# Will this change to a Trainium2 kernel pass its check?

The kernel runs 3 model parts in a row (tinyllama, hgrn, minicpm2) on the 8 cores of one Trainium2 chip. It is written with Tile and Bass and kept as a source tree under src/, which a build step joins into one file. The check builds it, runs it in the instruction-level simulator with the race detector on, and compares the outputs with a reference. The source before the change passes.

## The change

~~~diff
--- a/src/common/rows.py
+++ b/src/common/rows.py
@@ -2,12 +2,12 @@
     src = w.rearrange("(k p) n -> p k n", p=p)
     return [(lambda t: t[:], src if cols is None else src[:, :, cols])]
 def paired(w, at, width, slab):
-    v = w.rearrange("(c r) n -> c r n", r=slab)
+    v = w.rearrange("(c r) n -> r c n", r=slab)
     whole = slab // 128
-    out = [(lambda t, b=b: t[:, 8 * b : 8 * b + 8, at : at + width], v.rearrange("c r n -> r c n")[128 * b : 128 * b + 128]) for b in range(whole)]
-    for c in range(8):
-        half, k = slice(64 * (c % 2), 64 * (c % 2) + 64), 8 * whole + c // 2
-        out.append((lambda t, half=half, k=k: t[half, k, at : at + width], v[c, 128 * whole : slab]))
+    out = [(lambda t, b=b: t[:, 8 * b : 8 * b + 8, at : at + width], v[128 * b : 128 * b + 128]) for b in range(whole)]
+    rest = v[128 * whole : slab].rearrange("r (c h) n -> r h c n", h=2)
+    for h in range(2):
+        out.append((lambda t, h=h: t[64 * h : 64 * h + 64, 8 * whole : 8 * whole + 4, at : at + width], rest[:, h]))
     return out
 def join_halves(cx, every, col, n, *after):
     v = every.rearrange("p (c h) f -> p c h f", h=2)
--- a/src/schedule.py
+++ b/src/schedule.py
@@ -16,8 +16,10 @@
         with cx.critical("prompt"):
             prompt(cx, t, h, m)
         with cx.critical("recurrence"):
-            recurrence(cx, t, h, m)
+            recurrence(cx, t, h)
         store_y0(cx, h)
+        with cx.critical("recurrence_feed_forward"):
+            recurrence_feed_forward(cx, h)
         with cx.critical("decode_attention"):
             decode_attention(cx, h, m)
         store_y1(cx, h)
@@ -36,7 +38,7 @@
     tl, hl, ml = t_weights.loads(cx, ti), h_weights.loads(hi), m_weights.loads(mi)
     t.x1all, t.y0T, h.mixed, h.x1all, h.parts, m.seen = {}, {}, {}, {}, {}, {}
     rotary = lambda: t_weights.rotary(cx, t.p)
-    cx.stream = Stream(cx, [*tl[:6], rotary, *tl[6:-1], gate(t.x1all, 1), tl[-1], *hl[:-1], gate(h.mixed, 1), hl[-1], gate(h.x1all, 2), *ml[:3], gate(m.seen, "x"), *ml[3:]])
+    cx.stream = Stream(cx, [*tl[:6], rotary, *tl[6:-1], gate(t.x1all, 1), tl[-1], *hl[:-1], gate(t.y0T, 0), hl[-1], *ml[:2], gate(h.mixed, 1), *ml[2:]])
     t.p = t_plan.plan(cx)
     h.p = h_plan.plan(cx, t.p)
     m.p = m_plan.plan(cx, h.p)
@@ -91,25 +93,27 @@
     step(t.ends[0])
     weave(outs[2], t.ends[0])
     run(t.ends[1])
-def recurrence(cx, t, h, m):
+def recurrence(cx, t, h):
     three = range(3)
     h.glu_done, h.trail_free = t.glu_done, [t.down[2]]
     h_gates.join_columns(cx, h)
-    gates, x1s, ins = ([f(cx, h, i) for i in three] for f in (h_gates.gates, h_output.finish, h_in.ffn_in))
+    gates, h.x1s = ([f(cx, h, i) for i in three] for f in (h_gates.gates, h_output.finish))
     part = cx.exchange.ends("part")
     run(gates[0])
     step(t.ends[2])
     weave(gates[1], t.ends[2])
     h.msg_free, h.flow_free = cx.exchange.ends("y0"), [t.y0[2]]
     run(h_output.output(cx, h, 0, 0, *part))
+    run(gates[2])
     run(h_output.output(cx, h, 1, 1, *part))
-    run(gates[2])
-    step(x1s[0])
-    weave(h_output.output(cx, h, 2, 0, *cx.exchange.ends("s0")), x1s[0])
-    step(x1s[1])
-    weave(ins[0], x1s[1])
-    step(x1s[2])
-    weave(h_out.ffn_out(cx, h, 0, 1, *cx.exchange.ends("s1")), x1s[2])
+    step(h.x1s[0])
+    weave(h_output.output(cx, h, 2, 0, *cx.exchange.ends("s0")), h.x1s[0])
+    run(h.x1s[1])
+    arrived(cx, h.p.y0all, h.y0all)
+def recurrence_feed_forward(cx, h):
+    ins = [h_in.ffn_in(cx, h, i) for i in range(3)]
+    weave(ins[0], pause(4), h.x1s[2])
+    run(h_out.ffn_out(cx, h, 0, 1, *cx.exchange.ends("s1")))
     run(ins[1])
     run(h_out.ffn_out(cx, h, 1, 0, *cx.exchange.ends("s2")))
     h_out.finish(cx, h, 0)
@@ -117,7 +121,6 @@
     h_out.send_rows(cx, h, 0)
     run(h_out.ffn_out(cx, h, 2, 1, *cx.exchange.ends("half0")))
     cx.stream.free("wd2", cx.pe.now())
-    arrived(cx, h.p.y0all, h.y0all)
 def decode_attention(cx, h, m):
     keys = m_cache.turn_keys(cx, m)
     for _ in range(5):
~~~

## Review

The diff changes the gates of the weight stream, splits recurrence in two and moves arrived to an earlier place in src/schedule.py. What does the start of the schedule look like before the change, and where do gate and weave stand?

~~~text
$ cat -n src/schedule.py | sed -n '1,80p'
1	from types import SimpleNamespace
2	from src.common.consts import Consts
3	from src.common.context import Context
4	from src.common.order import pause, run, step, weave
5	from src.common.pipes import warm
6	from src.common.stream import Gate, Stream
7	from src.common.vectors import Vectors, own_rows
8	from src.hgrn import ffn_in as h_in, ffn_out as h_out, gates as h_gates, output as h_output, plan as h_plan, weights as h_weights
9	from src.minicpm2 import cache as m_cache, entry as m_entry, ffn as m_ffn, output as m_output, plan as m_plan, project as m_project, scores as m_scores, values as m_values, weights as m_weights
10	from src.tinyllama.config import NEXT, NEXT_D
11	from src.tinyllama import attend as t_attend, entry as t_entry, ffn_in as t_in, ffn_out as t_out, output as t_output, plan as t_plan, project as t_project, weights as t_weights
12	def build(tc, ins, outs):
13	    cx = Context(tc, ins, outs)
14	    with cx.stack:
15	        t, h, m = states(cx)
16	        with cx.critical("prompt"):
17	            prompt(cx, t, h, m)
18	        with cx.critical("recurrence"):
19	            recurrence(cx, t, h, m)
20	        store_y0(cx, h)
21	        with cx.critical("decode_attention"):
22	            decode_attention(cx, h, m)
23	        store_y1(cx, h)
24	        with cx.critical("decode_feed_forward"):
25	            decode_feed_forward(cx, m)
26	        cx.nc.sync.dma_start(out=outs[2][:, :], in_=m.p.y2all[:].rearrange("p c n -> p (c n)"))
27	def states(cx):
28	    t, h, m = SimpleNamespace(), SimpleNamespace(), SimpleNamespace()
29	    ti, hi, mi = cx.inputs("tinyllama"), cx.inputs("hgrn"), cx.inputs("minicpm2")
30	    cx.consts = Consts(cx)
31	    names, pieces = own_rows(h_weights.vectors(hi) + m_weights.vectors(mi))
32	    t.vectors = h.vectors = m.vectors = Vectors(cx, "late", names, pieces, cx.nc.gpsimd)
33	    t.own = Vectors(cx, "own_g", ["g", "g+"], t_weights.own_pieces(cx, ti), cx.nc.gpsimd)
34	    t.gains = Vectors(cx, "gains", range(16), t_weights.gain_pieces(ti), cx.nc.scalar, step=4)
35	    gate = lambda d, i: Gate(lambda: d.get(i))
36	    tl, hl, ml = t_weights.loads(cx, ti), h_weights.loads(hi), m_weights.loads(mi)
37	    t.x1all, t.y0T, h.mixed, h.x1all, h.parts, m.seen = {}, {}, {}, {}, {}, {}
38	    rotary = lambda: t_weights.rotary(cx, t.p)
39	    cx.stream = Stream(cx, [*tl[:6], rotary, *tl[6:-1], gate(t.x1all, 1), tl[-1], *hl[:-1], gate(h.mixed, 1), hl[-1], gate(h.x1all, 2), *ml[:3], gate(m.seen, "x"), *ml[3:]])
40	    t.p = t_plan.plan(cx)
41	    h.p = h_plan.plan(cx, t.p)
42	    m.p = m_plan.plan(cx, h.p)
43	    for s, names in ((t, "r hT projected turned v qkT p_read pT_read attended mixT mixed x1 x1_turned hid parts down y0 y0all"), (h, "s x1 x1_turned hid y1 y1all")):
44	        for n in names.split():
45	            setattr(s, n, {})
46	    t.glu_done, t.next = None, h.p
47	    h.y0all, h.y0T, h.y0, h.trailed, h.done, h.gate_free = t.y0all, t.y0T, t.y0, [None, None], [None, None], [None, None]
48	    m.keys = {}
49	    return t, h, m
50	def prompt(cx, t, h, m):
51	    three = range(3)
52	    t.vectors.clear()
53	    cx.stream.advance()
54	    cx.consts.identity()
55	    t.gains.load()
56	    cx.consts.masks()
57	    cx.exchange.open()
58	    t.gains.turn()
59	    for i in three:
60	        t_entry.entry(cx, t, i)
61	    t_weights.shape_rotary(cx, t.p)
62	    t.own.load()
63	    t_weights.own_columns(cx, t.p)
64	    t.vectors.load(t.vectors.cleared)
65	    h_weights.bias(cx, h.p)
66	    m_weights.rotary(cx, m.p)
67	    projects, attends, outputs, x1s, ins, outs, t.ends = ([f(cx, t, i) for i in three] for f in (t_project.project, t_attend.attend, t_output.output, t_output.finish, t_in.ffn_in, t_out.ffn_out, t_out.finish))
68	    warm(cx, 8, t.p.hT[0][:, 0:4, :].rearrange("p k t -> p (k t)"), *t.hT[0])
69	    step(*projects[:2])
70	    run(projects[0])
71	    step(projects[2])
72	    run(projects[1])
73	    weave(attends[0], projects[2])
74	    step(attends[1], attends[1])
75	    run(outputs[0], attends[1])
76	    t.vectors.turn()
77	    t.own.turn()
78	    step(attends[2], attends[2])
79	    run(outputs[1])
80	    step(x1s[0])
~~~

The last hunks of the diff change the body of recurrence in src/schedule.py, and decode_attention follows it. Which steps run after the moved arrived?

~~~text
$ cat -n src/schedule.py | sed -n '80,159p'
80	    step(x1s[0])
81	    weave(attends[2], x1s[0])
82	    run(outputs[2])
83	    step(x1s[1])
84	    t_in.join_columns(cx, t)
85	    weave(ins[0], x1s[1], pause(5), x1s[2])
86	    run(ins[1])
87	    h_weights.forget_bias(cx, h)
88	    m_weights.shape_rotary(cx, m.p)
89	    run(ins[2])
90	    run(outs[0], outs[1])
91	    step(t.ends[0])
92	    weave(outs[2], t.ends[0])
93	    run(t.ends[1])
94	def recurrence(cx, t, h, m):
95	    three = range(3)
96	    h.glu_done, h.trail_free = t.glu_done, [t.down[2]]
97	    h_gates.join_columns(cx, h)
98	    gates, x1s, ins = ([f(cx, h, i) for i in three] for f in (h_gates.gates, h_output.finish, h_in.ffn_in))
99	    part = cx.exchange.ends("part")
100	    run(gates[0])
101	    step(t.ends[2])
102	    weave(gates[1], t.ends[2])
103	    h.msg_free, h.flow_free = cx.exchange.ends("y0"), [t.y0[2]]
104	    run(h_output.output(cx, h, 0, 0, *part))
105	    run(h_output.output(cx, h, 1, 1, *part))
106	    run(gates[2])
107	    step(x1s[0])
108	    weave(h_output.output(cx, h, 2, 0, *cx.exchange.ends("s0")), x1s[0])
109	    step(x1s[1])
110	    weave(ins[0], x1s[1])
111	    step(x1s[2])
112	    weave(h_out.ffn_out(cx, h, 0, 1, *cx.exchange.ends("s1")), x1s[2])
113	    run(ins[1])
114	    run(h_out.ffn_out(cx, h, 1, 0, *cx.exchange.ends("s2")))
115	    h_out.finish(cx, h, 0)
116	    run(ins[2])
117	    h_out.send_rows(cx, h, 0)
118	    run(h_out.ffn_out(cx, h, 2, 1, *cx.exchange.ends("half0")))
119	    cx.stream.free("wd2", cx.pe.now())
120	    arrived(cx, h.p.y0all, h.y0all)
121	def decode_attention(cx, h, m):
122	    keys = m_cache.turn_keys(cx, m)
123	    for _ in range(5):
124	        step(keys)
125	    h_out.finish(cx, h, 1)
126	    h_out.finish(cx, h, 2)
127	    m.y1, m.early_free, m.hidden_free = h.y1[2], [h.x1[2]], cx.pe.now()
128	    m_entry.entry(cx, m)
129	    m.seen["x"] = m.xall
130	    m_project.clear_queries(cx, m)
131	    run(keys)
132	    h_out.send_rows(cx, h, 1)
133	    h_out.send_rows(cx, h, 2)
134	    m_project.project(cx, m)
135	    m_scores.scores(cx, m)
136	    m_values.values(cx, m)
137	    arrived(cx, h.p.y1all, h.y1all)
138	def decode_feed_forward(cx, m):
139	    m_output.output(cx, m)
140	    m_ffn.ffn_in(cx, m)
141	    m_ffn.ffn_out(cx, m)
142	    cx.exchange.finish()
143	    arrived(cx, [m.p.y2all], {0: m.y2all})
144	def arrived(cx, tiles, marks):
145	    sp = cx.nc.sync
146	    cx.hold(sp, *marks.values())
147	    sp.clobber_nop([sp.lower_ap(t[:]) for t in tiles])
148	def store_y0(cx, h):
149	    nc, out = cx.nc, cx.outs[0]
150	    for i in range(3):
151	        rows = out[128 * i : 128 * i + 128, :]
152	        nc.sync.dma_start(out=rows[:, 0:NEXT_D].rearrange("t (c n) -> t c n", c=8), in_=h.p.y0all[i][:, :, 0:NEXT])
153	        nc.sync.dma_start(out=rows[:, NEXT_D:].rearrange("t (c n) -> t c n", c=8), in_=h.p.y0all[i][:, :, NEXT:])
154	def store_y1(cx, h):
155	    for i in range(3):
156	        cx.nc.sync.dma_start(out=cx.outs[1][128 * i : 128 * i + 128, :], in_=h.p.y1all[i][:].rearrange("p c n -> p (c n)"))
~~~

Those lines showed the schedule: the stream's gates at line 39, x1s[2] woven after ffn_in 0, and arrived last. Line 6 names src.common.stream, whose gates the diff moves. How does Stream advance, and when does a gate or a slot stop it?

~~~text
$ cat -n src/common/stream.py | sed -n '1,75p'
1	from src.common.order import Mark
2	class Load:
3	    def __init__(self, name, shape, pieces):
4	        self.name, self.shape, self.pieces = name, shape, pieces
5	        self.after, self.freed, self.mark, self.tile = [], None, None, None
6	    def bytes(self):
7	        n = 2
8	        for x in self.shape[1:]:
9	            n *= x
10	        return -(-n // 32) * 32
11	class Pad:
12	    def __init__(self, size):
13	        self.size = size
14	class Gate:
15	    def __init__(self, mark):
16	        self.mark = mark
17	class Stream:
18	    SEMS = 14
19	    def __init__(self, cx, loads):
20	        self.cx, self.queue = cx, [x for x in loads if not isinstance(x, Pad)]
21	        self.loads = {x.name: x for x in loads if isinstance(x, Load)}
22	        self.sems = [cx.tc.alloc_semaphore(f"stream{k}") for k in range(self.SEMS)]
23	        self.counts, self.sent = [0] * self.SEMS, 0
24	        size = cx.arena.end["ring"] - cx.arena.start["ring"]
25	        head, live = 0, []
26	        for x in loads:
27	            if isinstance(x, Pad):
28	                head += x.size
29	            if not isinstance(x, Load):
30	                continue
31	            if head + x.bytes() > size:
32	                head = 0
33	            lo, hi = head, head + x.bytes()
34	            x.after = [y for a, b, y in live if a < hi and lo < b]
35	            left = [(a, min(b, lo), y) for a, b, y in live if a < lo] + [(max(a, hi), b, y) for a, b, y in live if b > hi]
36	            live = left + [(lo, hi, x)]
37	            x.tile = cx.arena.tile("ring", x.name, x.shape, at=lo)
38	            head = hi
39	    def advance(self):
40	        cx, nc = self.cx, self.cx.nc
41	        while self.queue and self._may_go(self.queue[0]):
42	            x = self.queue.pop(0)
43	            if isinstance(x, Gate):
44	                cx.hold(nc.sync, x.mark())
45	                continue
46	            if callable(x):
47	                x()
48	                continue
49	            if not x.pieces:
50	                x.mark = [m for y in x.after for m in y.freed]
51	                continue
52	            k = self.sent % self.SEMS
53	            self.sent += 1
54	            if self.counts[k]:
55	                cx.hold(nc.sync, Mark(self.sems[k], self.counts[k]))
56	            for y in x.after:
57	                cx.hold(nc.sync, *y.freed)
58	            for part, source in x.pieces:
59	                source = source(nc.sync) if callable(source) else source
60	                nc.sync.dma_start(out=part(x.tile), in_=source).then_inc(self.sems[k], 16)
61	                self.counts[k] += 16
62	            x.mark = Mark(self.sems[k], self.counts[k])
63	    def _may_go(self, x):
64	        return x.mark() is not None if isinstance(x, Gate) else callable(x) or all(y.freed is not None for y in x.after)
65	    def get(self, name):
66	        self.advance()
67	        x = self.loads[name]
68	        assert x.mark is not None, f"{name} has not been sent for"
69	        return x.tile, x.mark
70	    def free(self, name, *marks):
71	        self.loads[name].freed = marks
72	        self.advance()
~~~

Line 36 of src/schedule.py takes hl from h_weights.loads, and the diff's gate(t.y0T, 0) stands before the last of them. Which loads are in hl, and which use paired, whose pieces the diff regroups?

~~~text
$ cat -n src/hgrn/weights.py | sed -n '1,50p'
1	from src.common.order import Mark
2	from src.common.rows import paired, plain
3	from src.common.stream import Load
4	from src.common.types import ALU
5	from src.hgrn.config import D, FF, HALF, OWN
6	def loads(ins):
7	    yuf = [x for j, n in enumerate(("w_y", "w_u", "w_f")) for x in paired(ins[n], OWN * j, OWN, OWN)]
8	    out = [(lambda t: t[:, 0, :], ins["w_o"][0:128, :]), (lambda t: t[0:HALF, 1, :], ins["w_o"][128:OWN, :])]
9	    return [
10	        Load("wo2", [128, 2, D], out),
11	        Load("yu_half", [128, 12, 2 * HALF], []),
12	        Load("yuf", [128, 12, 3 * OWN], yuf),
13	        Load("h_wgu", [128, 12, 2 * FF], paired(ins["w_mgate"], 0, FF, OWN) + paired(ins["w_mup"], FF, FF, OWN)),
14	        Load("wd2", [128, 4, D], plain(ins["w_mdown"])),
15	    ]
16	def vectors(ins):
17	    return [("h_" + n, ins[n]) for n in ("g_a", "b_u", "b_f", "g_m")]
18	def bias(cx, p):
19	    sem = cx.tc.alloc_semaphore("b_o2_in")
20	    cx.nc.gpsimd.dma_start(out=p.b_o[:], in_=cx.inputs("hgrn")["b_o"][:].partition_broadcast(128)).then_inc(sem, 16)
21	    p.b_o_in = Mark(sem, 16)
22	def forget_bias(cx, s):
23	    cx.hold(cx.nc.vector, s.vectors.ready)
24	    s.b_f = cx.dve.tick(cx.nc.vector.tensor_scalar(s.p.b_f[:], s.vectors.col("h_b_f", 2), 1.5, 0.5, ALU.add, ALU.mult))
~~~

Line 13 of src/schedule.py makes a Context and line 4 imports step, weave and pause; the new code calls step and weave in recurrence, and weave and pause in recurrence_feed_forward. Where are critical and the generators' drivers defined in src, and where is stream.advance called?

~~~text
$ grep -rnE 'def (critical|hold|run|step|weave|pause|now|inputs)\b|stream\.|x1all|y0T\b|y0all|def loads|paired\(' src
src/minicpm2/output.py:7:    w, here = cx.stream.get("wo3")
src/minicpm2/output.py:11:    cx.stream.free("wo3", m)
src/minicpm2/output.py:18:    s.x1all = cx.exchange.gather("x13", p.xall[1][:], p.xm[1][:], end, stat)
src/minicpm2/values.py:6:    v, here = cx.stream.get("v3")
src/minicpm2/values.py:28:    cx.stream.free("v3", m)
src/minicpm2/project.py:11:    w, here = cx.stream.get("wqkv3")
src/minicpm2/project.py:18:    cx.stream.free("wqkv3", m)
src/minicpm2/weights.py:6:def loads(ins):
src/minicpm2/weights.py:10:        qkv += paired(ins[n], lo, w, OWN)
src/minicpm2/weights.py:16:        Load("wgu3", [128, 12, 2 * FF], paired(ins["w_gate"], 0, FF, OWN) + paired(ins["w_up"], FF, FF, OWN)),
src/minicpm2/ffn.py:10:    w, here = cx.stream.get("wgu3")
src/minicpm2/ffn.py:12:    joined = join_halves(cx, x[:], N, N, s.x1all)
src/minicpm2/ffn.py:13:    r = gathered_root(cx, p.cols[0:N, 0:3], x[:], 8, D, N, s.x1all)
src/minicpm2/ffn.py:17:        m = cx.pe.tick(chain(cx, bank.f[0:N, 0:FF], [(t, w[:, k, FF * h : FF * h + FF]) for k, t in enumerate(operand(x))], {0: [*free, here, s.x1all], 8: [joined]}))
src/minicpm2/ffn.py:19:    cx.stream.free("wgu3", m)
src/minicpm2/ffn.py:31:    w, here = cx.stream.get("wd3")
src/minicpm2/ffn.py:34:    cx.stream.free("wd3", m)
src/minicpm2/cache.py:8:    k, here = cx.stream.get("k3")
src/minicpm2/scores.py:8:    k, _ = cx.stream.get("k3")
src/minicpm2/scores.py:25:    cx.stream.free("k3", m)
src/schedule.py:37:    t.x1all, t.y0T, h.mixed, h.x1all, h.parts, m.seen = {}, {}, {}, {}, {}, {}
src/schedule.py:39:    cx.stream = Stream(cx, [*tl[:6], rotary, *tl[6:-1], gate(t.x1all, 1), tl[-1], *hl[:-1], gate(h.mixed, 1), hl[-1], gate(h.x1all, 2), *ml[:3], gate(m.seen, "x"), *ml[3:]])
src/schedule.py:43:    for s, names in ((t, "r hT projected turned v qkT p_read pT_read attended mixT mixed x1 x1_turned hid parts down y0 y0all"), (h, "s x1 x1_turned hid y1 y1all")):
src/schedule.py:47:    h.y0all, h.y0T, h.y0, h.trailed, h.done, h.gate_free = t.y0all, t.y0T, t.y0, [None, None], [None, None], [None, None]
src/schedule.py:53:    cx.stream.advance()
src/schedule.py:119:    cx.stream.free("wd2", cx.pe.now())
src/schedule.py:120:    arrived(cx, h.p.y0all, h.y0all)
src/schedule.py:152:        nc.sync.dma_start(out=rows[:, 0:NEXT_D].rearrange("t (c n) -> t c n", c=8), in_=h.p.y0all[i][:, :, 0:NEXT])
src/schedule.py:153:        nc.sync.dma_start(out=rows[:, NEXT_D:].rearrange("t (c n) -> t c n", c=8), in_=h.p.y0all[i][:, :, NEXT:])
src/common/order.py:10:    def now(self):
src/common/order.py:23:def run(*stages):
src/common/order.py:27:def step(*stages):
src/common/order.py:30:def pause(gaps):
src/common/order.py:33:def weave(main, *others):
src/common/rows.py:4:def paired(w, at, width, slab):
src/common/context.py:22:    def critical(self, name):
src/common/context.py:32:    def inputs(self, layer):
src/tinyllama/ffn_out.py:8:    w, here = cx.stream.get("wd")
src/tinyllama/ffn_out.py:15:        cx.stream.free("wd", s.down[i])
src/tinyllama/ffn_out.py:26:    s.y0T[i] = cx.exchange.gather(f"y0t{i}", s.next.y0T[i][:], p.y0m[i][:], out, stat)
(76 lines in all)
~~~

The grep put critical in src/common/context.py line 22 and showed, at src/tinyllama/ffn_out.py line 26, y0T set by a gather. Stream.advance blocks nc.sync at holds in queue order, so sync order is a hazard. What do critical and hold do, and can a mark cross a critical block?

~~~text
$ cat -n src/common/context.py | sed -n '1,60p'
1	from contextlib import ExitStack, contextmanager
2	from src.common.arena import Arena
3	from src.common.exchange import Exchange
4	from src.common.order import Holds, Progress
5	class Context:
6	    def __init__(self, tc, ins, outs):
7	        self.tc, self.nc, self.ins, self.outs = tc, tc.nc, ins, outs
8	        self.stack = ExitStack()
9	        self.arena = Arena(tc.nc, self.stack)
10	        self.section, self.hold = None, Holds(self)
11	        self.pe, self.act, self.dve, self.pool = self.counters = [Progress(self, n) for n in ("pe", "act", "dve", "pool")]
12	        self.exchange = Exchange(self)
13	        self.pids = {}
14	        self.stream = self.consts = self.squared = None
15	    def pid(self, engine):
16	        if engine.engine not in self.pids:
17	            self.pids[engine.engine] = engine.partition_id()
18	        return self.pids[engine.engine]
19	    def progress(self):
20	        return [c.now() for c in self.counters]
21	    @contextmanager
22	    def critical(self, name):
23	        self.section, self.arena.touched, done = name, {}, {}
24	        for c in self.counters:
25	            c.count = 0
26	        with self.tc.tile_critical(name=name, done=done):
27	            yield
28	            for m in filter(None, self.progress()):
29	                done[m.sem, m.value] = [x.tensor[:] for x in self.arena.touched.values()]
30	    def hold_pool(self, *marks):
31	        self.hold(self.nc.gpsimd, self.pool.now(), *marks)
32	    def inputs(self, layer):
33	        return {k[len(layer) + 1 :]: v for k, v in self.ins.items() if k.startswith(layer + "_")}
~~~

The grep put now at src/common/order.py line 10 and step, pause, weave at lines 27 to 33. The diff hands h.x1s[2] to weave unstarted after pause(4), across the two blocks. How do weave and pause drive them, and what does a mark from now mean?

~~~text
$ cat -n src/common/order.py | sed -n '1,60p'
1	from collections import namedtuple
2	Mark = namedtuple("Mark", "sem value section", defaults=(None,))
3	class Progress:
4	    def __init__(self, cx, name):
5	        self.cx, self.sem, self.count = cx, cx.tc.alloc_semaphore(name), 0
6	    def tick(self, inst):
7	        inst.then_inc(self.sem, 1)
8	        self.count += 1
9	        return self.now()
10	    def now(self):
11	        return Mark(self.sem, self.count, self.cx.section) if self.count else None
12	class Holds:
13	    def __init__(self, cx):
14	        self.cx, self.passed = cx, {}
15	    def __call__(self, engine, *marks):
16	        for m in marks:
17	            if m is None or m.section not in (None, self.cx.section):
18	                continue
19	            key = engine.engine, m.sem.name, m.section
20	            if self.passed.get(key, 0) < m.value:
21	                engine.wait_ge(m.sem, m.value)
22	                self.passed[key] = m.value
23	def run(*stages):
24	    for s in stages:
25	        for _ in s:
26	            pass
27	def step(*stages):
28	    for s in stages:
29	        next(s, None)
30	def pause(gaps):
31	    for _ in range(gaps):
32	        yield
33	def weave(main, *others):
34	    left = list(others)
35	    for _ in main:
36	        while left:
37	            if next(left[0], left) is left:
38	                left.pop(0)
39	                continue
40	            break
41	    run(*left)
~~~

Holds in src/common/order.py lines 16-18 drops a mark whose section is over; context.py line 29 lists arena.touched for the block's end. Hazard: x1s[2] is made before the new boundary and starts after it, so a counter mark of recurrence that it waits for would lapse. How does the arena of context.py line 9 fill touched and place tiles?

~~~text
$ cat -n src/common/arena.py | sed -n '1,80p'
1	from src.common.types import BF16, F32, U8
2	AREAS = {
3	    "const": 7040,
4	    "ring": 121600,
5	    "early": 20128,
6	    "flow": 10368,
7	    "mix": 12288,
8	    "entry": 12416,
9	    "parts": 12288,
10	    "work": 16512,
11	}
12	class Placed:
13	    def __init__(self, arena, tensor):
14	        self.arena, self.tensor, self.name, self.shape = arena, tensor, tensor.name, tensor.shape
15	    def __getitem__(self, key):
16	        self.arena.touched[self.name] = self
17	        return self.tensor[key]
18	class Bank(Placed):
19	    f = property(lambda self: self[:])
20	    h = property(lambda self: self[:].bitcast(BF16))
21	class Ring:
22	    def __init__(self, banks):
23	        self.left = [(b, ()) for b in banks]
24	    def take(self):
25	        return self.left.pop(0)
26	    def give(self, bank, *marks):
27	        self.left.append((bank, marks))
28	class Arena:
29	    def __init__(self, nc, stack):
30	        self.nc, self.touched = nc, {}
31	        pad = -nc.sbuf_base % 32
32	        base = nc.sbuf_base + pad
33	        self.slab = stack.enter_context(nc.sbuf_tensor("arena", [128, pad + sum(AREAS.values())], U8))
34	        self.start, self.end, self.used = {}, {}, {}
35	        for name, size in AREAS.items():
36	            self.start[name], self.end[name], self.used[name] = base, base + size, base
37	            base += size
38	        self.banks = [Bank(self, stack.enter_context(nc.psum_tensor(f"bank{i}", [128, 512], F32))) for i in range(8)]
39	        self.small, self.wide = Ring(self.banks[0:2]), Ring(self.banks[2:8])
40	    def tile(self, area, name, shape, dtype=BF16, at=None):
41	        size = (4 if dtype == F32 else 2) * _product(shape[1:])
42	        offset = self.used[area] if at is None else self.start[area] + at
43	        assert offset + size <= self.end[area], f"{name}: {size} bytes at {offset - self.start[area]} of area {area}"
44	        if at is None:
45	            self.used[area] = -(-(offset + size) // 32) * 32
46	        return Placed(self, self.nc.alloc_sbuf_tensor_at(name, list(shape), dtype, offset=offset))
47	    def reuse(self, area, at=0):
48	        self.used[area] = self.start[area] + at
49	def _product(xs):
50	    n = 1
51	    for x in xs:
52	        n *= x
53	    return n
~~~

Lines 10-14 of src/hgrn/weights.py name hgrn's ring loads; the diff splits hgrn's stages in recurrence over two blocks. Hazard: a stage's waits on counters or on the stream may lapse or block. Which lines in src/hgrn hold, free, gather, scatter, yield and take now, and in which stage?

~~~text
$ grep -rnE '^def |stream\.|exchange\.|yield|_free|now\(\)|x1all|y0all|mixed\[|touch' src/hgrn
src/hgrn/ffn_out.py:4:def ffn_out(cx, s, i, slot, *free):
src/hgrn/ffn_out.py:6:    w, here = cx.stream.get("wd2")
src/hgrn/ffn_out.py:8:    s.parts[i] = yield from send_partial(cx, f"half{i}", p.stage[slot], p.parts[i], groups_of(OWN), hid, [w[:, k, :] for k in range(BLOCKS)], here, s.hid[i], *free)
src/hgrn/ffn_out.py:9:def finish(cx, s, i):
src/hgrn/ffn_out.py:15:def send_rows(cx, s, i):
src/hgrn/ffn_out.py:16:    s.y1all[i] = cx.exchange.gather(f"y1r{i}", s.p.y1all[i][:], s.p.y1[i][:], s.y1[i])
src/hgrn/gates.py:6:def join_columns(cx, s):
src/hgrn/gates.py:7:    w, here = cx.stream.get("yuf")
src/hgrn/gates.py:8:    half, room = cx.stream.get("yu_half")
src/hgrn/gates.py:12:def gates(cx, s, i):
src/hgrn/gates.py:14:    w, here = cx.stream.get("yuf")
src/hgrn/gates.py:15:    half, _ = cx.stream.get("yu_half")
src/hgrn/gates.py:35:            yield
src/hgrn/gates.py:37:        cx.stream.free("yuf", marks[4])
src/hgrn/gates.py:38:        cx.stream.free("yu_half", marks[4])
src/hgrn/gates.py:43:def _recur(cx, s, i, h, y, uf, line, mark):
src/hgrn/gates.py:47:    cx.hold(nc.vector, mark, line, s.gate_free[h])
src/hgrn/gates.py:64:    cx.hold(nc.vector, feed, s.trailed[h], *(s.trail_free if i == 0 else ()))
src/hgrn/gates.py:67:    s.done[h] = s.gate_free[h] = tick(nc.vector.tensor_tensor(p.sm[i][0:rows, T * h : T * h + T], trail, gate[:, 0, :], ALU.mult))
src/hgrn/config.py:5:def operand(every):
src/hgrn/output.py:6:def output(cx, s, i, slot, *free):
src/hgrn/output.py:8:    w, here = cx.stream.get("wo2")
src/hgrn/output.py:10:    s.mixed[i] = yield from send_partial(cx, f"s{i}", p.stage[slot], p.mixed[i], groups_of(OWN), lhs, [w[:, 0, :], w[0:HALF, 1, :]], here, *s.s[i], *free)
src/hgrn/output.py:12:        cx.stream.free("wo2", cx.pe.now())
src/hgrn/output.py:13:def finish(cx, s, i):
src/hgrn/output.py:15:    cx.hold_pool(s.y0[i], p.b_o_in, *s.flow_free)
src/hgrn/output.py:19:            cx.hold_pool(*s.msg_free)
src/hgrn/output.py:21:    bank, m = add_parts(cx, p.mixed[i], slice(0, T), s.mixed[i])
src/hgrn/output.py:27:    yield
src/hgrn/output.py:28:    cx.hold(nc.scalar, *s.msg_free)
src/hgrn/output.py:30:    s.x1_turned[i] = cx.pe.now()
src/hgrn/output.py:32:    s.x1all[i] = cx.exchange.gather(f"x1_2{i}", p.x1all[i][:], p.x1m[i][:], end, stat, s.x1m_clear)
src/hgrn/plan.py:3:def plan(cx, before):
src/hgrn/plan.py:9:    p.y0all = [tile("mix", f"y0all{i}", [128, 8, 256], at=4096 * i) for i in three]
src/hgrn/plan.py:11:    p.x1all = [tile("entry", f"x1all2_{i}", [128, 8, 258], at=4128 * i) for i in three]
src/hgrn/weights.py:6:def loads(ins):
src/hgrn/weights.py:16:def vectors(ins):
src/hgrn/weights.py:18:def bias(cx, p):
src/hgrn/weights.py:22:def forget_bias(cx, s):
src/hgrn/ffn_in.py:6:def ffn_in(cx, s, i):
(44 lines in all)
~~~

Arena lines 15-17 record every tile indexed inside a block, and line 9 of src/hgrn/plan.py puts y0all in area mix, apart from the ring. Open hazard: counter marks of recurrence lapse in recurrence_feed_forward. What does tile_critical with done, from context.py line 26, wait for at each end?

~~~text
$ grep -rnE 'tile_critical|critical.*done|done.*critical|clobber_nop' lib/concourse
(library or docs, not printed)
~~~

That grep showed a declaration of tile_critical at lib/concourse/tile_rust.pyi line 849, while the rule for done stood in no printed line. The hazard from Holds lines 16-18 remains open. Does the text there say what the entry of a block and a done mark order, and for which engines and semaphores?

~~~text
$ cat -n lib/concourse/tile_rust.pyi | sed -n '849,926p'
(library or docs, not printed)
~~~

Line 854 gives only the type of done, so those lines did not show which engines wait. Open hazards are lapsed marks at the new boundary and reuse of the counters after store_y0. Do the docs pages say what entry, exit and done of tile_critical order or clear?

~~~text
$ grep -rnE 'tile_critical|`?done=|done\[|critical section|inside a critical' docs
(library or docs, not printed)
~~~

The docs lines (02-tile.md) showed that, with done=, values are counted from the entry of each section, and that a tile listed under several keys counts as finished once all of them are reached; they did not show when counters are cleared. That point and the unopened bodies of exchange and h_output.finish stay open. Does the changed kernel pass?

## Verdict

1. The change regroups paired's pieces, changes stream gates, runs gates[2] before output 1, splits recurrence and moves arrived, with store_y0, ahead of the feed-forward.
2. Pieces: index (c h) with h=2 sends slab c to half c%2 and block 8*whole + c//2, as before. stream.py lines 58-62 add 16 per piece and mark the total, so fewer pieces keep the mark right.
3. Ring memory: Stream.__init__ lines 26-38 ignores gates, and the loads keep their order, so offsets and after stay. Line 64 still demands freed, and line 57 holds those marks.
4. Sync queue: a gate is popped when its mark exists (line 64), so its hold follows the traced producer. Arrived holds y0all, likely gathered in t.ends, which line 102 completes. A cycle is unlikely; the exchange was not read.
5. y0all: the old store_y0 stood after ffn_in and ffn_out of all three tiles, so that part already ran while y0all was unstored. The new order stores earlier.
6. Split, the greatest risk: Holds lines 17-18 drops recurrence marks in the new block. x1s[2] starts there, so no generator is suspended at the boundary. context.py line 29 lists each tile touched (arena.py line 16) under done; this likely replaces the dropped waits. Counter reuse after store_y0 stays open, though store_y0 before decode_attention had that form.
7. Weighed together, passing is likeliest.

Forecast: passes.

## The check

~~~text
tile_stack_tinyllama_hgrn_minicpm2.py: 44 modules, 1459 lines
Relative error of output 0 in the simulator: 4.346e-03
Relative error of output 1 in the simulator: 6.054e-03
Relative error of output 2 in the simulator: 5.971e-03
1 passed
~~~

## What the pass rests on

The changed kernel passed. The moved arrived is the wait that stands before the earlier store_y0, while its marks' maker was not read. Where do y0all marks and other marks of arrivals come from, and who waits for them in src?

~~~text
$ grep -rnE 'y0all|def gather|def ends|wait_inc|send_partial|arrived\(|remote|acquire|synchronizes|own_sem' src
src/schedule.py:45:    for s, names in ((t, "r hT projected turned v qkT p_read pT_read attended mixT mixed x1 x1_turned hid parts down y0 y0all"), (h, "s x1 x1_turned hid y1 y1all")):
src/schedule.py:49:    h.y0all, h.y0T, h.y0, h.trailed, h.done, h.gate_free = t.y0all, t.y0T, t.y0, [None, None], [None, None], [None, None]
src/schedule.py:112:    arrived(cx, h.p.y0all, h.y0all)
src/schedule.py:140:    arrived(cx, h.p.y1all, h.y1all)
src/schedule.py:146:    arrived(cx, [m.p.y2all], {0: m.y2all})
src/schedule.py:147:def arrived(cx, tiles, marks):
src/schedule.py:155:        nc.sync.dma_start(out=rows[:, 0:NEXT_D].rearrange("t (c n) -> t c n", c=8), in_=h.p.y0all[i][:, :, 0:NEXT])
src/schedule.py:156:        nc.sync.dma_start(out=rows[:, NEXT_D:].rearrange("t (c n) -> t c n", c=8), in_=h.p.y0all[i][:, :, NEXT:])
src/common/norm.py:12:def gathered_root(cx, cols, every, slots, width, n, *after):
src/common/reduce.py:7:def send_partial(cx, name, stage, every, groups, lhs, weights, *after):
src/common/exchange.py:7:    def gather(self, name, every, mine, *after):
src/common/exchange.py:15:        pool.remote_dma_broadcast_einops(every.bitcast(I32), mine.bitcast(I32), remote_sem=arrived, local_sem=done, **pattern)
src/common/exchange.py:16:        end = Mark(done, pool.remote_dma_broadcast_local_sem_inc)
src/common/exchange.py:23:    def ends(self, *kinds):
src/tinyllama/ffn_out.py:3:from src.common.reduce import add_parts, groups_of, send_partial
src/tinyllama/ffn_out.py:12:    s.parts[i] = yield from send_partial(cx, f"part{i}", p.stage[slot], p.parts[i], groups_of(NEXT, REST), hid, rows, here, s.hid[i], s.attended[2], *cx.exchange.ends("mix"))
src/tinyllama/ffn_out.py:27:    s.y0all[i] = cx.exchange.gather(f"y0r{i}", s.next.y0all[i][:], y[:])
src/tinyllama/output.py:3:from src.common.reduce import add_parts, groups_of, send_partial
src/tinyllama/output.py:10:    s.mixed[i] = yield from send_partial(cx, f"mix{i}", p.stage[i % 2], p.mixed[i], groups_of(NEXT, REST), lhs, [w[:, k, :] for k in range(2)], here, s.mixT[i], *cx.exchange.ends(f"mix{i - 2}"))
src/hgrn/ffn_out.py:1:from src.common.reduce import add_parts, groups_of, send_partial
src/hgrn/ffn_out.py:8:    s.parts[i] = yield from send_partial(cx, f"half{i}", p.stage[slot], p.parts[i], groups_of(OWN), hid, [w[:, k, :] for k in range(BLOCKS)], here, s.hid[i], *free)
src/hgrn/output.py:3:from src.common.reduce import add_parts, groups_of, send_partial
src/hgrn/output.py:10:    s.mixed[i] = yield from send_partial(cx, f"s{i}", p.stage[slot], p.mixed[i], groups_of(OWN), lhs, [w[:, 0, :], w[0:HALF, 1, :]], here, *s.s[i], *free)
src/hgrn/plan.py:9:    p.y0all = [tile("mix", f"y0all{i}", [128, 8, 256], at=4096 * i) for i in three]
~~~

Line 26 of src/tinyllama/ffn_out.py sets y0T by a gather, and src/schedule.py line 49 (47 before the change) aliases h.y0all to t.y0all. Does finish in src/tinyllama/ffn_out.py set y0all too, and from what mark?

~~~text
$ cat -n src/tinyllama/ffn_out.py | sed -n '1,40p'
1	from src.common.norm import squares
2	from src.common.pipes import turn_out
3	from src.common.reduce import add_parts, groups_of, send_partial
4	from src.common.types import ALU, F32
5	from src.tinyllama.config import HALF, NEXT, REST, T, WHOLE
6	def ffn_out(cx, s, i):
7	    p = s.p
8	    w, here = cx.stream.get("wd")
9	    hid = [p.hid[i][:, T * k : T * k + T] for k in range(WHOLE)] + [p.hid[i][0:HALF, T * WHOLE : T * WHOLE + T]]
10	    rows = [w[:, k, :] for k in range(WHOLE)] + [w[0:HALF, WHOLE, :]]
11	    slot = (2, 0, 1)[i]
12	    s.parts[i] = yield from send_partial(cx, f"part{i}", p.stage[slot], p.parts[i], groups_of(NEXT, REST), hid, rows, here, s.hid[i], s.attended[2], *cx.exchange.ends("mix"))
13	    s.down[i] = cx.pe.now()
14	    if i == 2:
15	        cx.stream.free("wd", s.down[i])
16	def finish(cx, s, i):
17	    nc, p = cx.nc, s.p
18	    bank, m = add_parts(cx, p.parts[i], slice(0, T), s.parts[i])
19	    y = p.y0[i]
20	    cx.hold(nc.vector, m, s.x1[i])
21	    s.y0[i] = end = cx.dve.tick(nc.vector.tensor_tensor(y[:], bank.f[:, 0:256], p.x1[:, i, :], ALU.add))
22	    cx.arena.wide.give(bank, end)
23	    yield
24	    out = turn_out(cx, y, 256, p.y0m[i], s.vectors.col("h_g_a", 2), end, s.vectors.ready)
25	    stat = squares(cx, p.junk[:, 0:NEXT], y[:, 0:NEXT], p.y0m[i][:].bitcast(F32)[:, 128:129], end)
26	    s.y0T[i] = cx.exchange.gather(f"y0t{i}", s.next.y0T[i][:], p.y0m[i][:], out, stat)
27	    s.y0all[i] = cx.exchange.gather(f"y0r{i}", s.next.y0all[i][:], y[:])
~~~

Line 3 of src/common/context.py imports the Exchange whose gather and ends feed the marks. What semaphore does a gather's mark name, does it carry a section, and which engine issues the send?

~~~text
$ cat -n src/common/exchange.py | sed -n '1,80p'
1	from src.common.order import Mark
2	from src.common.types import F32, I32
3	class Exchange:
4	    ARRIVALS = 16
5	    def __init__(self, cx):
6	        self.cx, self.sent = cx, []
7	    def gather(self, name, every, mine, *after):
8	        return self._send(name, every, mine, after, repeat="R p f -> S p R f")
9	    def scatter(self, name, every, mine, *after):
10	        return self._send(name, every, mine, after, rearrange="R p (S f) -> S p R f")
11	    def _send(self, name, every, mine, after, **pattern):
12	        cx, pool = self.cx, self.cx.nc.gpsimd
13	        arrived, done = (cx.tc.alloc_semaphore(f"{name}_{end}") for end in ("in", "out"))
14	        cx.hold(pool, *after)
15	        pool.remote_dma_broadcast_einops(every.bitcast(I32), mine.bitcast(I32), remote_sem=arrived, local_sem=done, **pattern)
16	        end = Mark(done, pool.remote_dma_broadcast_local_sem_inc)
17	        self.sent.append((name, end))
18	        return Mark(arrived, self.ARRIVALS)
19	    def open(self):
20	        cx, t = self.cx, self.cx.consts.minus_half
21	        every = cx.arena.tile("const", "hello", [128, 8, 1], F32)
22	        self.opened = self.gather("hello", every[:], t[:], cx.consts.half_ready)
23	    def ends(self, *kinds):
24	        return [end for name, end in self.sent if name.startswith(kinds)]
25	    def finish(self):
26	        self.cx.hold(self.cx.nc.gpsimd, self.opened, *self.ends(""))
~~~

The lines showed that finish in src/tinyllama/ffn_out.py line 27 sets y0all from a gather, whose mark is an arrival semaphore of 16 without a section, sent on gpsimd. The grep showed y0all marks used in arrived at src/schedule.py line 112. Does the kernel fail when that hold has no marks, while clobber_nop stays?

The change leaves arrived at the end of recurrence, which it shortens, before store_y0. Its hold on nc.sync makes the stores wait for the arrivals of gathers y0r0 to y0r2, each of which has its own semaphore (src/common/exchange.py lines 13-18). The grep showed no other use of these marks as a wait, and done lists counters of local engines alone. Without the marks, a store may read y0all while a peer's remote write is unordered with it, so the race detector should name a data race.

~~~diff
--- a/src/schedule.py
+++ b/src/schedule.py
@@ -109,7 +109,7 @@
     step(h.x1s[0])
     weave(h_output.output(cx, h, 2, 0, *cx.exchange.ends("s0")), h.x1s[0])
     run(h.x1s[1])
-    arrived(cx, h.p.y0all, h.y0all)
+    arrived(cx, h.p.y0all, {})
 def recurrence_feed_forward(cx, h):
     ins = [h_in.ffn_in(cx, h, i) for i in range(3)]
     weave(ins[0], pause(4), h.x1s[2])
~~~

The build should succeed and the run should stop with a RaceCondition between a remote write of y0all by a y0r gather and the sync engine's clobber_nop or its store of y0all to output 0.

~~~text
tile_stack_tinyllama_hgrn_minicpm2.py: 44 modules, 1459 lines
E   concourse.bass_interp.WorkerRaceCondition: Worker process crashed during simulation: 1 (exit code 1), 2 (exit code 1), 3 (exit code 1), 4 (exit code 1), 5 (exit code 1), 6 (exit code 1), 7 (exit code 1)
E   Worker 1 raised bass_rust.RaceCondition: Multi-core race on timed_kernel/y0all0_194: prior op issued by core 0, current op issued by core 0 (detected on core 0)
E   READ(timed_kernel/y0all0_194) without proper synchronization with prior op WRITE(timed_kernel/y0all0_194) that updates y0r0_in to 12, but this READ only waited on y0r0_in >= 0. The current op is SDMA packets on HWDGE queue of SP (qSPDynamicHW) engines 0,1,2,3,4,5,6,7,8,9,10,11,12,13,14,15 (#82 on engine 0).
E   Prior Instruction I-1921 :  PL RemoteDMABroadcastHostgenTriggerAnt out=[dt.int32@timed_kernel/y0all0_194_set:[[1024, 128], [1, 1024]]] in=[dt.int32@timed_kernel/y0_0_161_set:[[128, 128], [1, 128]]] contiguous_bytes=512 remote_sem=149 remote_sem_name=y0r0_in local_sem_update=SyncUpdate(sync_type='semaphore', id=150, ant_name='y0r0_out', update_mode='sem-add-imm', update_value=16, update_reg=None) src_stride_d=0 src_stride_i=262144 src_stride_j=0 dst_stride_s=512 dst_stride_i=262144 dst_stride_j=0 dim_i=128 dim_j=1 dst_shared=False cce=0 cce_dtype=0 replica_group_size=8 port_peer_only=False  layer=timed_kernel
E   Current Instruction I-2537 :  SP DMACopy wait:S[pe]>=170 out=[dt.bfloat16@out_0_set:[[2048, 128], [192, 8], [1, 192]]] in=[dt.bfloat16@timed_kernel/y0all0_194_set:[[2048, 128], [256, 8], [1, 192]]] queue=qSPDynamicHW mode=Copy oob_is_err=True cce_op=AluOpType.bypass single_packet=False ant_dge_precooked=True  update:S[DMAHW0_88]+=16 layer=timed_kernel
E   Prior WRITE AP: PhysicalAccessPattern(ap=[[1024, 128], [1, 128]], offset=0, dtype=dt.int32, dynamic_ap_info=None, memref='timed_kernel/y0all0_194', memsetref='timed_kernel/y0all0_194_set', shape_register=None, bass_ap=None)
E   Current READ AP: PhysicalAccessPattern(ap=[[2048, 128], [256, 8], [1, 192]], offset=0, dtype=dt.bfloat16, dynamic_ap_info=None, memref='timed_kernel/y0all0_194', memsetref='timed_kernel/y0all0_194_set', shape_register=None, bass_ap=None)
E   Shadow view of prior WRITE:391
E   Shadow view of current READ:1248
E   Prior Instruction Traceback:
E     File "test_sim_stack_tinyllama_hgrn_minicpm2.py", line 1161, in test_tile_stack_tinyllama_hgrn_minicpm2
E       _rtest()
E     File "test_sim_stack_tinyllama_hgrn_minicpm2.py", line 867, in test_tile_stack_tinyllama_hgrn_minicpm2
E       _ret = tile_stack_tinyllama_hgrn_minicpm2_kernel(tc, ins, outs)
E     File "src/main.py:6, in tile_stack_tinyllama_hgrn_minicpm2_kernel
E       schedule__build(tc, ins, outs)
E     File "src/schedule.py:17, in schedule__build
E       schedule__prompt(cx, t, h, m)
E     File "src/schedule.py:94, in schedule__prompt
E       common_order__weave(outs[2], t.ends[0])
E     File "src/common/order.py:37, in common_order__weave
E       if next(left[0], left) is left:
E     File "src/tinyllama/ffn_out.py:27, in tinyllama_ffn_out__finish
E       s.y0all[i] = cx.exchange.gather(f"y0r{i}", s.next.y0all[i][:], y[:])
E     File "src/common/exchange.py:8, in gather
E       return self._send(name, every, mine, after, repeat="R p f -> S p R f")
E     File "src/common/exchange.py:15, in _send
E       pool.remote_dma_broadcast_einops(every.bitcast(common_types__I32), mine.bitcast(common_types__I32), remote_sem=arrived, local_sem=done, **pattern)
E     File "concourse/bass.py", line 830, in remote_dma_broadcast_einops
E   Current Instruction Traceback:
E     File "test_sim_stack_tinyllama_hgrn_minicpm2.py", line 1161, in test_tile_stack_tinyllama_hgrn_minicpm2
E       _rtest()
E     File "test_sim_stack_tinyllama_hgrn_minicpm2.py", line 867, in test_tile_stack_tinyllama_hgrn_minicpm2
E       _ret = tile_stack_tinyllama_hgrn_minicpm2_kernel(tc, ins, outs)
E     File "src/main.py:6, in tile_stack_tinyllama_hgrn_minicpm2_kernel
E       schedule__build(tc, ins, outs)
E     File "src/schedule.py:20, in schedule__build
E       schedule__store_y0(cx, h)
E     File "src/schedule.py:155, in schedule__store_y0
E       nc.sync.dma_start(out=rows[:, 0:tinyllama_config__NEXT_D].rearrange("t (c n) -> t c n", c=8), in_=h.p.y0all[i][:, :, 0:tinyllama_config__NEXT])
E   caused by RuntimeError: in instruction I-2537: OpDebugInfo(OpDebugInfoData { op_name: None, tensorizer_id: None, filename: Some("tile_stack_tinyllama_hgrn_minicpm2.py"), lineno: Some(1434), bass_funcname: Some("schedule__store_y0"), kernel_name: Some("test_tile_stack_tinyllama_hgrn_minicpm2:timed_kernel"), 
E   (The other workers' errors are in this exception's `raised`, and on stderr.)
1 failed
~~~

## Why

In the changed src/schedule.py, arrived stands at the end of the shortened recurrence, ahead of store_y0. Its hold puts waits on nc.sync for the marks of the gathers y0r0 to y0r2, which src/tinyllama/ffn_out.py line 27 stores in y0all; these marks carry no section, so the section test in Holds does not drop them. With all three marks removed and clobber_nop kept, the run ended in a RaceCondition: the store's read of y0all0 carried a wait for pe >= 170, but of y0r0_in it had waited only for >= 0. That run bears out these waits taken together; the new boundary, the changed gates, the regrouped pieces and the earlier gates[2] rest on the pass alone. In these runs, storing y0all held with the arrival marks waited for on nc.sync, and raced without them.

Read before the verdict: src/schedule.py:1-80, src/schedule.py:80-159, src/common/stream.py:1-75, src/hgrn/weights.py:1-50, src/common/context.py:1-60, src/common/order.py:1-60, src/common/arena.py:1-80, lib/concourse/tile_rust.pyi:849-926.
